# Will this change to a Trainium2 kernel pass its check?

The kernel runs 3 model parts in a row (falcon3, mt5d, qwen306) on the 8 cores of one Trainium2 chip. It is written with Tile and Bass and kept as a source tree under src/, which a build step joins into one file. The check builds it, runs it in the instruction-level simulator with the race detector on, and compares the outputs with a reference. The source before the change passes.

## The change

~~~diff
--- a/src/mt5d/cross.py
+++ b/src/mt5d/cross.py
@@ -74,6 +74,7 @@
     product = lambda i, tiles, n: out.product(k, out.side_by_side(k.bank[BANKS[i]], n, PARTS[i][0][0]), w, mix, tiles, 24 * PARTS[i][1], n, first=False)
     k.P.wait(*p.w_in["wo"], *p.w_in["wcq"])
     full = [k.P.up(product(u, PARTS[u][0], 144)) for u in range(3)]
+    p.mix_arrived = full[0]
     h_in, kept, sq = [], [], []
     for u in range(3):
         h_in.append(stream(k, u, full[u]))
--- a/src/qwen306/qkv.py
+++ b/src/qwen306/qkv.py
@@ -5,7 +5,8 @@
 def take_x(k, A):
     p = k.q
     b = k.bank[A]
-    k.V.wait(added(k, b[:, 0:96], lambda s: k.m.next_in[:, s, :]))
+    p.x_arrived = added(k, b[:, 0:96], lambda s: k.m.next_in[:, s, :])
+    k.V.wait(p.x_arrived)
     k.dve.tensor_copy(p.x0[:, 0:6, :], b[:, 0:96].rearrange("p (i n) -> p i n", i=6))
     p.x_in = k.V.up(k.dve.tensor_copy(p.x0[:, 6:8, :], b[:, 0:32].rearrange("p (i n) -> p i n", i=2)))
     p.norm.begin(p.x0[:], "qwen306_g_a", p.x_in, p.h)
--- a/src/schedule.py
+++ b/src/schedule.py
@@ -41,7 +41,7 @@
     for t in range(2):
         with Section(k):
             if t == 0:
-                k.w.hold_sent(p.mix[0])
+                k.w.hold_sent(p.mix[1])
                 load.gate_up(k, 0, "up", 0, 1)
             wo.run(k, t)
         wo.send(k, t)
@@ -52,7 +52,7 @@
     wo.send_squares(k)
     wo.send_residual(k)
     with Section(k):
-        k.w.hold_sent(p.x1g[0])
+        k.w.hold_sent(p.x1g[1])
         k.w.depth = 4
         load.gate_up(k, 0, "up", 1, 2)
         load.gate_up(k, 1)
@@ -65,6 +65,7 @@
         down.first(k)
         down.product(k, (4, 5))
         m_load.self_attention(k, lambda i: load.down(k, 1, 4, ((0,), (1,), (2, 3))[i]))
+        load.down(k, 2, 4)
     down.send(k)
 def mt5d(k):
     p = k.m
@@ -80,20 +81,13 @@
     with Section(k):
         k.w.hold(p.norm.factors(k.bank[5]))
         m_load.cross_attention(k)
+        m_load.head_rows(k, "co")
         down.product(k, (9,))
     qkv.send_factors(k)
     with Section(k):
         down.product(k, (7, 10))
     with Section(k):
         m_attention.run(k)
-        k.w.hold(p.mix_in)
-        m_load.head_rows(k, "co")
-        q_load.keys(k, 0, 4)
-        m_load.paired(k, "gate", "w_gate")
-        m_load.paired(k, "up", "w_up")
-        load.down(k, 2, 4)
-        q_load.keys(k, 4, 8)
-        m_load.plain(k, "down", "w_down")
     m_attention.send(k)
     down.send_rest(k, 0, 160)
     with Section(k):
@@ -107,9 +101,14 @@
         q_qkv.gains(k)
     with Section(k):
         cross.run(k)
-        k.w.hold(*out.parts(k, "wco", (0, 1, 2, 5)))
+        k.w.hold(p.mix_arrived)
+        q_load.keys(k, 0, 4)
+        m_load.paired(k, "gate", "w_gate")
+        m_load.paired(k, "up", "w_up")
+        m_load.plain(k, "down", "w_down")
+        q_load.keys(k, 4, 8)
         q_load.front(k, "q")
-        q_load.front(k, "kv")
+        out.parts(k, "wco", (0, 1, 2, 5))
     out.send(k)
     with Section(k):
         k.turner.run(k, 7, (4, 6, 7))
@@ -121,16 +120,14 @@
     qkv.send(k, p.h)
     with Section(k):
         k.w.hold(p.norm.factors(k.bank[6]))
-        q_load.values(k, 0, 2)
+        q_load.front(k, "kv")
         tables(k, GELU)
         down.product(k, (14, 15))
     qkv.send_factors(k)
     with Section(k):
         k.turner.run(k, 6, (4, 5, 7))
     with Section(k):
-        k.w.hold(m_ffn.run(k))
-        q_load.values(k, 2, 8)
-        q_load.rest(k)
+        m_ffn.run(k)
     m_ffn.send_next(k)
     out.send(k)
 def qwen306(k):
@@ -141,6 +138,9 @@
     down.send_rest(k, 160, 368)
     with Section(k):
         q_qkv.take_x(k, 4)
+        k.w.hold(p.x_arrived)
+        q_load.values(k, 0, 8)
+        q_load.rest(k)
         warm(k, 7, 4)
         q_qkv.run(k, 4, 5, 6, 3)
         warm(k, 7, 5)
~~~

## Review

The diff moves weight loads between sections and changes several holds. What does src/schedule.py look like before the change, and in what order do the sections and holds stand?

~~~text
$ cat -n src/schedule.py | sed -n '1,80p'
1	from src.common.consts import Consts
2	from src.common.exchange import Exchange
3	from src.common.kernel import Kernel
4	from src.common.lines import Section
5	from src.common.norms import Columns
6	from src.common.warm import warm
7	from src.falcon3 import attention, down, ffn, front, load, plan, reduce, wo
8	from src.mt5d import attention as m_attention, config as m_config, cross, ffn as m_ffn, load as m_load, memory, out, plan as m_plan, qkv, reduce as m_reduce
9	from src.qwen306 import attention as q_attention, cache, config as q_config, ffn as q_ffn, load as q_load, plan as q_plan, qkv as q_qkv
10	LN_EXP, SILU, GELU = "natural_log_exp_and_others", "silu_and_others", "gelu_apprx_tanh_and_others"
11	def tables(k, name):
12	    k.act.preload_act_table_set(name)
13	def falcon3(k):
14	    p = k.f
15	    with Section(k):
16	        tables(k, LN_EXP)
17	        k.w.depth = 6
18	        load.x(k)
19	        k.c.make(k)
20	        load.gain(k)
21	        load.turn_rows(k)
22	        k.c.load(k)
23	        k.rank = k.pool.partition_id()
24	        load.own_x(k)
25	        k.c.load_core(k)
26	        load.qkv(k)
27	        k.sp_rank = k.sp.partition_id()
28	        k.head = k.sp_rank % m_config.ACTIVE
29	        load.wo(k)
30	        load.gate_up(k, 0, "gate")
31	        k.c.make_rest(k)
32	        front.run(k)
33	    attention.send(k, 0)
34	    with Section(k):
35	        attention.second(k)
36	    attention.send(k, 1)
37	    with Section(k):
38	        k.c.turn_cols(k, k.bank[6])
39	        front.own_x(k)
40	        warm(k, 4, 11)
41	    for t in range(2):
42	        with Section(k):
43	            if t == 0:
44	                k.w.hold_sent(p.mix[0])
45	                load.gate_up(k, 0, "up", 0, 1)
46	            wo.run(k, t)
47	        wo.send(k, t)
48	    with Section(k):
49	        wo.squares(k)
50	        wo.residual(k)
51	        warm(k, 4, 14)
52	    wo.send_squares(k)
53	    wo.send_residual(k)
54	    with Section(k):
55	        k.w.hold_sent(p.x1g[0])
56	        k.w.depth = 4
57	        load.gate_up(k, 0, "up", 1, 2)
58	        load.gate_up(k, 1)
59	        ffn.start(k)
60	        for group in (2, 3):
61	            load.gate_up(k, group)
62	        load.down(k, 0, 4)
63	        k.w.depth = 6
64	        ffn.finish(k, lambda: tables(k, SILU))
65	        down.first(k)
66	        down.product(k, (4, 5))
67	        m_load.self_attention(k, lambda i: load.down(k, 1, 4, ((0,), (1,), (2, 3))[i]))
68	    down.send(k)
69	def mt5d(k):
70	    p = k.m
71	    with Section(k):
72	        qkv.gained(k, ("wq", "wk", "wv"), "mt5d_g_a")
73	        down.others(k, 6)
74	        down.product(k, (6,))
75	    with Section(k):
76	        tables(k, LN_EXP)
77	        p.norm.square(p.y0[:], reduce.add_up(k, 0, 4))
78	        down.product(k, (8,), by_dve=True)
79	    qkv.send(k, p.y0)
80	    with Section(k):
~~~

Lines 1 to 80 gave the order of the falcon3 sections, with hold_sent on p.mix[0] and p.x1g[0]. What order of sections and holds do the mt5d and qwen306 parts have?

~~~text
$ cat -n src/schedule.py | sed -n '80,159p'
80	    with Section(k):
81	        k.w.hold(p.norm.factors(k.bank[5]))
82	        m_load.cross_attention(k)
83	        down.product(k, (9,))
84	    qkv.send_factors(k)
85	    with Section(k):
86	        down.product(k, (7, 10))
87	    with Section(k):
88	        m_attention.run(k)
89	        k.w.hold(p.mix_in)
90	        m_load.head_rows(k, "co")
91	        q_load.keys(k, 0, 4)
92	        m_load.paired(k, "gate", "w_gate")
93	        m_load.paired(k, "up", "w_up")
94	        load.down(k, 2, 4)
95	        q_load.keys(k, 4, 8)
96	        m_load.plain(k, "down", "w_down")
97	    m_attention.send(k)
98	    down.send_rest(k, 0, 160)
99	    with Section(k):
100	        qkv.gained(k, ("wcq",), "mt5d_g_c")
101	        cross.residual(k)
102	        memory.turn(k, range(5), (3, 4, 5, 6, 3))
103	        memory.keys(k, (4, 5))
104	        memory.take_values(k, 6, 4, 5, memory.values(k, 6, 4, 5), k.V, k.dve.tensor_copy)
105	        reduce.copy(k)
106	        q_attention.zeros(k)
107	        q_qkv.gains(k)
108	    with Section(k):
109	        cross.run(k)
110	        k.w.hold(*out.parts(k, "wco", (0, 1, 2, 5)))
111	        q_load.front(k, "q")
112	        q_load.front(k, "kv")
113	    out.send(k)
114	    with Section(k):
115	        k.turner.run(k, 7, (4, 6, 7))
116	        down.product(k, (11, 12))
117	    with Section(k):
118	        out.take(k, 5, p.x[:])
119	        p.norm.begin(p.x[:], "mt5d_g_m", p.x_in, p.h)
120	        down.product(k, (13,), by_dve=True)
121	    qkv.send(k, p.h)
122	    with Section(k):
123	        k.w.hold(p.norm.factors(k.bank[6]))
124	        q_load.values(k, 0, 2)
125	        tables(k, GELU)
126	        down.product(k, (14, 15))
127	    qkv.send_factors(k)
128	    with Section(k):
129	        k.turner.run(k, 6, (4, 5, 7))
130	    with Section(k):
131	        k.w.hold(m_ffn.run(k))
132	        q_load.values(k, 2, 8)
133	        q_load.rest(k)
134	    m_ffn.send_next(k)
135	    out.send(k)
136	def qwen306(k):
137	    p = k.q
138	    with Section(k):
139	        tables(k, LN_EXP)
140	        k.turner.run(k, 3, (4, 5, 6))
141	    down.send_rest(k, 160, 368)
142	    with Section(k):
143	        q_qkv.take_x(k, 4)
144	        warm(k, 7, 4)
145	        q_qkv.run(k, 4, 5, 6, 3)
146	        warm(k, 7, 5)
147	        q_attention.scores(k, 4, 5, 6)
148	        warm(k, 7, 7)
149	        q_attention.turned(k, 4, 5, 6)
150	        q_attention.mixed(k, 4)
151	        q_ffn.parts(k, p.wo, p.mix, 2, 2, p.part[0], p.mix_in, p.w_in["wo"])
152	    q_ffn.send(k, p.sum1, p.part[0])
153	    with Section(k):
154	        k.w.hold_sent(p.part[0])
155	        q_load.plain(k, "down", "w_down")
156	        m_reduce.run(k, (3, 4))
157	        reduce.rows(k, (5, 6), reduce.add_up(k, 1, 1))
158	    y0_in = reduce.send(k)
159	    y1_in = m_reduce.send(k)
~~~

Where are hold, hold_sent and depth of the weight queue defined and used in src/?

~~~text
$ grep -rnE 'hold_sent|def hold|\.w\.hold|w\.depth|\.depth|hold\(' src
src/schedule.py:17:        k.w.depth = 6
src/schedule.py:44:                k.w.hold_sent(p.mix[0])
src/schedule.py:55:        k.w.hold_sent(p.x1g[0])
src/schedule.py:56:        k.w.depth = 4
src/schedule.py:63:        k.w.depth = 6
src/schedule.py:81:        k.w.hold(p.norm.factors(k.bank[5]))
src/schedule.py:89:        k.w.hold(p.mix_in)
src/schedule.py:110:        k.w.hold(*out.parts(k, "wco", (0, 1, 2, 5)))
src/schedule.py:123:        k.w.hold(p.norm.factors(k.bank[6]))
src/schedule.py:131:        k.w.hold(m_ffn.run(k))
src/schedule.py:154:        k.w.hold_sent(p.part[0])
src/common/stream.py:7:        self.depth, self.marks, self.held = 4, [], []
src/common/stream.py:11:        if len(self.marks) >= self.depth:
src/common/stream.py:12:            self.line.wait(self.marks[-self.depth])
src/common/stream.py:19:    def hold(self, *marks):
src/common/stream.py:21:    def hold_sent(self, tensor):
~~~

The hold functions stand in src/common/stream.py at lines 19 and 21, with the depth test at line 11 and its wait at line 12. How does the stream issue loads and apply held marks?

~~~text
$ cat -n src/common/stream.py | sed -n '1,50p'
1	from src.common.lines import Counter
2	DEPTH = 6
3	class Stream:
4	    def __init__(self, k):
5	        self.k, self.line = k, k.S
6	        self.slots = [Counter(k, f"w{i}") for i in range(DEPTH)]
7	        self.depth, self.marks, self.held = 4, [], []
8	    def load(self, tensor, dst, src):
9	        slot = self.slots[len(self.marks) % DEPTH]
10	        self.line.wait((slot, slot.n))
11	        if len(self.marks) >= self.depth:
12	            self.line.wait(self.marks[-self.depth])
13	        mark = slot.up(self.line.eng.dma_start(out=dst, in_=src), 16, self.line)
14	        self.marks.append(mark)
15	        for touched in ((tensor.name, True), *self.held):
16	            self.k.section.touch(mark, *touched)
17	        self.held = []
18	        return mark
19	    def hold(self, *marks):
20	        self.line.wait(*marks)
21	    def hold_sent(self, tensor):
22	        sp = self.line.eng
23	        sp.clobber_nop([sp.lower_ap(tensor[:])])
24	        self.held.append((tensor.name, True))
25	class Batch:
26	    def __init__(self, k, name, line):
27	        self.k, self.count, self.tensors, self.line = k, Counter(k, name), set(), line
28	    def load(self, tensor, dst, src):
29	        self.count.up(self.line.eng.dma_start(out=dst, in_=src), 16, self.line)
30	        self.tensors.add(tensor.name)
31	    def close(self):
32	        mark = (self.count, self.count.n)
33	        for name in self.tensors:
34	            self.k.section.touch(mark, name, True)
35	        return mark
~~~

Stream.load waits on its slot's latest count and the mark that stands depth loads back; hold waits on the S line, and hold_sent issues a clobber_nop on the tensor and passes the name to one touch. What do Section, Counter and touch in src/common/lines.py order, both inside and between sections?

~~~text
$ cat -n src/common/lines.py | sed -n '1,80p'
1	class Counter:
2	    def __init__(self, k, name):
3	        self.k, self.sem, self.n, self.base, self.clocks = k, k.tc.alloc_semaphore(name), 0, 0, {}
4	        k.counters.append(self)
5	    def up(self, ins, by=1, line=None):
6	        ins.then_inc(self.sem, by)
7	        self.n += by
8	        self.clocks[self.n] = dict(line.seen)
9	        return self, self.n
10	def implies(mark, other):
11	    (who, n), (c, m) = mark, other
12	    return n >= m if who is c else who.clocks[n].get(c, 0) >= m
13	class Line(Counter):
14	    def __init__(self, k, eng, name):
15	        super().__init__(k, name)
16	        self.eng, self.seen, self.name, self.open = eng, {}, name, set()
17	    def up(self, ins):
18	        mark = super().up(ins, 1, self)
19	        for touched in self.open:
20	            self.k.section.touch(mark, *touched)
21	        self.open = set()
22	        return mark
23	    def wait(self, *marks):
24	        for m in marks:
25	            if m is None:
26	                continue
27	            who, n = m
28	            if n > who.base and n > self.seen.get(who, 0):
29	                self.eng.wait_ge(who.sem, n - who.base)
30	                for c, v in (*who.clocks[n].items(), (who, n)):
31	                    self.seen[c] = max(v, self.seen.get(c, 0))
32	class Engine:
33	    def __init__(self, line):
34	        self.line = line
35	    def __getattr__(self, name):
36	        method, line = getattr(self.line.eng, name), self.line
37	        def call(*args, **kw):
38	            named = (("out" if i == 0 else "", a) for i, a in enumerate(args))
39	            for key, a in (*named, *kw.items()):
40	                if hasattr(a, "tensor"):
41	                    line.open.add((a.tensor.name, key in ("out", "accum_out")))
42	            return method(*args, **kw)
43	        return call
44	class Section:
45	    def __init__(self, k):
46	        self.k, self.done, self.last = k, {}, {}
47	    def __enter__(self):
48	        for c in self.k.counters:
49	            c.base = c.n
50	        self.body = self.k.tc.tile_critical(done=self.done)
51	        self.body.__enter__()
52	        self.k.section = self
53	        return self
54	    def touch(self, mark, name, writes):
55	        who, n = mark
56	        self.last.setdefault((name, writes), {})[who] = n
57	    def marks(self, name):
58	        found = dict(self.last.get((name, True), {}))
59	        if not (found and name in self.k.arena.constants):
60	            for who, n in self.last.get((name, False), {}).items():
61	                found[who] = max(n, found.get(who, 0))
62	        found = list(found.items())
63	        return [m for m in found if not any(implies(o, m) for o in found if o is not m)]
64	    def __exit__(self, *exc):
65	        if exc[0] is None:
66	            for c in self.k.counters:
67	                if c.n > c.base:
68	                    self.done[c.sem, c.n - c.base] = []
69	                assert not getattr(c, "open", None), f"{c.name}: no mark behind the uses of {c.open}"
70	            for name in dict.fromkeys(name for name, _ in self.last):
71	                for who, n in self.marks(name):
72	                    self.done.setdefault((who.sem, n - who.base), []).append(self.k.arena.tensors[name][:])
73	        self.k.section = None
74	        return self.body.__exit__(*exc)
~~~

lines.py showed that a wait on a mark from a closed section is skipped (line 28) and that done lists per tensor marks for Tile. Open hazards: the co rows load earlier, and keys, the kv part of front, values and rest load elsewhere. Where do the mt5d tiles lie, and with which live spans?

~~~text
$ cat -n src/mt5d/plan.py | sed -n '1,80p'
1	from src.common.arena import BF16, F32
2	from src.common.stages import F_DOWN, F_DOWN2, F_FFN, F_FFN2, F_FRONT, M_CO, M_CROSS, M_FFN, M_MID, M_OUT, M_QKV, M_SELF, Q_ATT, Q_QKV
3	from src.mt5d.config import KEYS
4	class Plan:
5	    def __init__(self, a):
6	        self.w_in = {}
7	        A = a.region("A", 24, 15)
8	        self.mem = A.take("m_mem", [128, 5, 768], BF16, (F_DOWN, M_CROSS))
9	        self.memT = A.take("m_memT", [128, 6, 640], BF16, (F_DOWN, M_CROSS))
10	        A = a.region("A")
11	        self.wo = A.take("m_wo", [128, 6, 768], BF16, (F_FFN, M_CROSS))
12	        self.xs = A.take("m_xs", [128, 6, 192], F32, (M_MID, M_CROSS))
13	        self.xsq = a.region("A", 45.75).take("m_xsq", [128, 6, 192], BF16, (M_MID, M_CROSS))
14	        self.xh = a.region("E", 8).take("m_xh", [128, 6, 192], BF16, (M_MID, M_CROSS))
15	        D = a.region("D")
16	        for n in ("wck", "wcv", "wq", "wk", "wv", "wcq"):
17	            setattr(self, n, D.take("m_" + n, [128, 6, 128], BF16, (F_FRONT, M_CROSS)))
18	        self.wco = D.take("m_wco", [128, 768], BF16, (F_FRONT, M_CO))
19	        self.ck = D.take("m_ck", [128, 640], BF16, (F_FRONT, M_CROSS))
20	        self.cv = D.take("m_cv", [128, 5, 128], BF16, (F_FRONT, M_CROSS))
21	        B = a.region("B0")
22	        self.gate = B.take("m_gate", [128, 6, 256], BF16, (F_FFN2, M_FFN))
23	        self.up = B.take("m_up", [128, 6, 256], BF16, (F_FFN2, M_FFN))
24	        self.down = B.take("m_down", [128, 2, 768], BF16, (F_FFN2, M_FFN))
25	        self.h_all = B.take("m_h_all", [128, 8, 144], BF16, (M_QKV, M_FFN))
26	        self.r_all = B.take("m_r_all", [128, 8, 24], F32, (M_QKV, M_FFN))
27	        self.mix_all = B.take("m_mix_all", [128, 8, 192], BF16, (M_SELF, M_CROSS))
28	        self.part_in = B.take("m_part_in", [128, 8, 144], BF16, (M_SELF, Q_ATT))
29	        self.next_in = B.take("m_next_in", [128, 8, 96], BF16, (M_FFN, Q_QKV))
30	        self.part = B.take("m_part", [128, 8, 6, 24], BF16, (M_SELF, Q_ATT))
31	        self.next = B.take("m_next", [128, 6, 16], BF16, (M_FFN, Q_ATT))
32	        self.hid = B.take("m_hid", [128, 2, 192], BF16, (M_FFN, M_FFN))
33	        self.l_g, self.l_act = B.take("m_l_g", [128, 64], F32, (M_FFN, M_FFN)), B.take("m_l_act", [128, 32], F32, (M_FFN, M_FFN))
34	        self.l_hid = B.take("m_l_hid", [128, 2, 16], BF16, (M_FFN, M_FFN))
35	        self.g = [B.take(f"m_g{i}", [128, 2, 192], F32, (M_FFN, M_FFN)) for i in range(2)]
36	        self.act = [B.take(f"m_act{i}", [128, 192], F32, (M_FFN, M_FFN)) for i in range(2)]
37	        self.y1T = B.take("m_y1T", [128, 6, 24], BF16, (M_OUT, Q_ATT))
38	        self.y1r = B.take("m_y1r", [24, 768], BF16, (M_OUT, Q_ATT))
39	        S = a.region("S", 4, 4)
40	        live = (F_DOWN2, Q_ATT)
41	        self.y0 = S.take("m_y0", [128, 6, 24], BF16, live)
42	        self.x = S.take("m_x", [128, 6, 24], F32, live)
43	        self.h = S.take("m_h", [128, 6, 24], BF16, live)
44	        self.sq = S.take("m_sq", [128, 6, 24], BF16, live)
45	        self.r = S.take("m_r", [128, 24], F32, live)
46	        self.small = S.take("m_small", [128, 16], F32, live)
47	        self.qk = S.take("m_qk", [128, 2, 192], BF16, live)
48	        self.mix = S.take("m_mix", [128, 192], BF16, live)
49	        self.inv = S.take("m_inv", [128, 192], F32, live)
50	        self.memT_in, self.cv_in = [], []
51	        S = a.region("S", 13, 8)
52	        self.vT = S.take("m_vT", [128, 192], BF16, (M_QKV, M_SELF))
53	        self.v = S.take("m_v", [128, 2, 128], BF16, (M_QKV, M_SELF))
54	        self.p = [S.take(f"m_p{g}", [128, n], BF16, (M_SELF, M_SELF)) for g, n in enumerate(KEYS)]
55	        self.pT = [S.take(f"m_pT{g}", [128, -(-n // 128), 128], BF16, (M_SELF, M_SELF)) for g, n in enumerate(KEYS)]
56	        S = a.region("S", 13, 8)
57	        self.cp = [S.take(f"m_cp{g}", [128, 640], BF16, (M_CROSS, M_CROSS)) for g in range(3)]
58	        self.cpT = [S.take(f"m_cpT{g}", [128, 5, 128], BF16, (M_CROSS, M_CROSS)) for g in range(3)]
~~~

Where do the qwen306 tiles lie, and with which live spans?

~~~text
$ cat -n src/qwen306/plan.py | sed -n '1,80p'
1	from src.common.arena import BF16, F32
2	from src.common.stages import F_FFN2, M_CO, M_FFN, Q_ATT, Q_FFN, Q_OUT, Q_QKV
3	class Plan:
4	    def __init__(self, a):
5	        self.w_in = {}
6	        B = a.region("B1")
7	        self.v_past, self.k_rows = ([B.take(f"q_{n}{h}", [128, 2, 4, 128], BF16, (F_FFN2 + 1, last)) for h in range(8)]
8	                                    for n, last in (("v_past", Q_ATT), ("k_rows", Q_QKV)))
9	        self.kT = a.region("A", 24).take("q_kT", [128, 16, 512], BF16, (M_CO, Q_ATT))
10	        C = a.region("C")
11	        self.gate, self.up = (C.take("q_" + n, [128, 8, 384], BF16, (M_FFN, Q_FFN)) for n in ("gate", "up"))
12	        self.sum1 = a.region("X").take("q_sum1", [128, 8, 128], BF16, (M_CO, Q_OUT))
13	        self.sum2 = a.region("B0", 29.5).take("q_sum2", [128, 8, 128], BF16, (M_CO, Q_OUT))
14	        A = a.region("A")
15	        late = (M_CO, Q_OUT)
16	        self.wq = A.take("q_wq", [128, 8, 256], BF16, late)
17	        self.wk = A.take("q_wk", [128, 8, 128], BF16, late)
18	        self.wv = A.take("q_wv", [128, 8, 128], BF16, late)
19	        self.wo = A.take("q_wo", [128, 2, 1024], BF16, late)
20	        self.down = A.take("q_down", [128, 3, 1024], BF16, late)
21	        E = a.region("E", 0, 8)
22	        live = (M_CO, Q_OUT)
23	        self.qpad = E.take("q_qpad", [128, 16, 32], BF16, live)
24	        self.qrow = E.take("q_qrow", [128, 4, 32], BF16, live)
25	        self.x = E.take("q_x", [128, 8, 16], F32, live)
26	        self.x0 = E.take("q_x0", [128, 8, 16], BF16, live)
27	        self.h = E.take("q_h", [128, 8, 16], BF16, live)
28	        self.sq = E.take("q_sq", [128, 8, 16], BF16, live)
29	        self.r = E.take("q_r", [128, 16], F32, live)
30	        self.col = E.take("q_col", [16, 1], F32, live)
31	        self.u, self.usq, self.ur, self.t, self.gain, self.gain_cos = (
32	            E.take("q_" + n, [128, 48], F32, live) for n in ("u", "usq", "ur", "t", "gain", "gain_cos"))
33	        self.inv = E.take("q_inv", [128, 32], F32, live)
34	        self.k = E.take("q_k", [128, 16], BF16, live)
35	        self.v = E.take("q_v", [16, 128], BF16, live)
36	        self.s2 = E.take("q_s2", [128, 16], F32, live)
37	        self.small = E.take("q_small", [128, 8], F32, live)
38	        self.p = E.take("q_p", [128, 528], BF16, live)
39	        self.pT = E.take("q_pT", [128, 5, 32], BF16, live)
40	        self.mix = E.take("q_mix", [128, 2, 16], BF16, live)
41	        self.part = [E.take(f"q_part{i}", [128, 128], BF16, live) for i in range(2)]
42	        self.g = E.take("q_g", [128, 2, 48], F32, live)
43	        self.act = E.take("q_act", [128, 48], F32, live)
44	        self.hid = E.take("q_hid", [128, 3, 16], BF16, live)
45	        S = a.region("S", 13, 5)
46	        self.y2T = S.take("q_y2T", [128, 8, 16], BF16, (Q_FFN, Q_OUT))
47	        self.y2r = S.take("q_y2r", [16, 1024], BF16, (Q_FFN, Q_OUT))
~~~

The plans put m_wo at A from 0 (6*768*2 = 9216 bytes, until M_CROSS) and q_wq at A 0 (8*256*2 = 4096 bytes, from M_CO). Hazards: q_wq over m_wo behind only mix_arrived; same-section reads of late loads; blocking holds. Which products read m_wo in cross.py, around full[0]?

~~~text
$ cat -n src/mt5d/cross.py | sed -n '1,80p'
1	from src.common import norms, softmax
2	from src.common.kernel import ACT, ALU, X, ds
3	from src.mt5d import attention, memory, out
4	from src.mt5d.config import DIM, GROUPS, HALVES, OWN, SCALE
5	PARTS = (((0, 1), 0, 6), ((2, 3), 0, 6), ((4, 5), 0, 6), (tuple(range(6)), 6, 2))
6	BANKS = (0, 1, 2, 7)
7	R, MINUS = 12, 14
8	def part(i):
9	    tiles, core, n = PARTS[i]
10	    return slice(tiles[0], tiles[-1] + 1), slice(24 * core, 24 * core + 24 * n)
11	def residual(k):
12	    for (tiles, core, n), bank in zip(PARTS, BANKS):
13	        for i in tiles:
14	            at = 24 * n * (i - tiles[0])
15	            mm = k.pe.matmul(k.bank[bank][:, at:at + 24 * n].rearrange("p (r n) -> p r n", r=n), k.c.ident[:],
16	                             k.m.h_all[:, core:core + n, 24 * i:24 * i + 24], start=i == tiles[0], stop=False, skip_group_check=True)
17	    k.P.up(mm)
18	def product_of(k, i):
19	    tiles, _, n = PARTS[i]
20	    return k.bank[BANKS[i]][:, 0:24 * n * len(tiles)].rearrange("p (i n) -> p i n", n=24 * n)
21	def stream(k, i, full):
22	    k.A.wait(full)
23	    return k.A.up(k.act.copy(k.m.xh[(slice(None), *part(i))], product_of(k, i)))
24	def keep(k, i, after):
25	    k.V.wait(after)
26	    return k.V.up(k.dve.tensor_copy(k.m.xs[(slice(None), *part(i))], product_of(k, i)))
27	def squares(k, i, h_in):
28	    at = (slice(None), *part(i))
29	    k.A.wait(h_in)
30	    return k.A.up(k.act.activation(k.m.xsq[at], k.m.xh[at], ACT.Square))
31	def own(k, after):
32	    k.G.wait(*after)
33	    k.m.x_in = k.G.up(k.pool.tensor_copy(k.m.x[:], k.m.xs[:, :, ds(k.rank * OWN, OWN)]))
34	def q(k, t, bank, tiles):
35	    p = k.m
36	    lo, n = HALVES[t]
37	    for j in tiles:
38	        mm = k.pe.matmul(bank[:, 0:n], p.wcq[:, j, :], p.xh[:, j, lo:lo + n], start=j == 0, stop=j == 5)
39	    return mm
40	def sums(k, t, bank, after):
41	    p = k.m
42	    lo, n = HALVES[t]
43	    k.P.wait(*after)
44	    for row in range(0, 128, n):
45	        for j in range(6):
46	            mm = k.pe.matmul(bank[row:row + n, 0:1], p.xsq[:, j, lo:lo + n], k.c.ones[:, 0:1], start=j == 0, stop=j == 5)
47	    return k.P.up(mm)
48	def scores(k, g):
49	    p = k.m
50	    for head, token, n, row in GROUPS[g]:
51	        half = slice(64 * head, 64 * head + 64)
52	        for bank, lo, hi in ((g, 0, 512), (3 + g, 512, 640)):
53	            mm = k.pe.matmul(k.bank[bank][row:row + n, 0:hi - lo], p.qk[half, 0, token:token + n], p.ck[half, lo:hi], start=True, stop=True)
54	    return k.P.up(mm)
55	def maxima(k, g, full, factor):
56	    p = k.m
57	    m, m2, r, minus = (p.small[:, i:i + 1] for i in (g, 3 + g, R + g // 2, MINUS + g // 2))
58	    k.V.wait(full)
59	    k.dve.reduce_max(m, k.bank[g][:], X)
60	    last = k.V.up(k.dve.reduce_max(m2, k.bank[3 + g][:, 0:128], X))
61	    if g != 1:
62	        k.V.wait(factor)
63	        last = k.V.up(k.dve.tensor_scalar(minus, r, -1.0, None, ALU.mult))
64	    k.V.wait(last)
65	    return k.V.up(k.dve.scalar_tensor_tensor(m, m, m2, minus, ALU.max, ALU.mult))
66	def exps(k, g, ready):
67	    p = k.m
68	    m, scale = (p.small[:, i:i + 1] for i in (g, R + g // 2))
69	    softmax.exps(k, p.cp[g][:, 0:512], k.bank[g][:], m, scale, ready)
70	    return softmax.exps(k, p.cp[g][:, 512:640], k.bank[3 + g][:, 0:128], m, scale, ready)
71	def run(k):
72	    p = k.m
73	    mix, w = p.mix_all, p.wo
74	    product = lambda i, tiles, n: out.product(k, out.side_by_side(k.bank[BANKS[i]], n, PARTS[i][0][0]), w, mix, tiles, 24 * PARTS[i][1], n, first=False)
75	    k.P.wait(*p.w_in["wo"], *p.w_in["wcq"])
76	    full = [k.P.up(product(u, PARTS[u][0], 144)) for u in range(3)]
77	    h_in, kept, sq = [], [], []
78	    for u in range(3):
79	        h_in.append(stream(k, u, full[u]))
80	        kept.append(keep(k, u, h_in[u]))
~~~

What do q_load.keys, front, values and rest write, and does any of them wait for another mark?

~~~text
$ cat -n src/qwen306/load.py | sed -n '1,70p'
1	def paired(k, name, source):
2	    dst = getattr(k.q, name)
3	    src = k.ins["qwen306_" + source].rearrange("(c p m) n -> p c (m n)", p=128, m=2)
4	    k.q.w_in[name] = [k.w.load(dst, dst[:].rearrange("p (c m) n -> p c (m n)", m=2), src)]
5	def plain(k, name, source):
6	    dst = getattr(k.q, name)
7	    k.q.w_in[name] = [k.w.load(dst, dst[:], k.ins["qwen306_" + source].rearrange("(k p) n -> p k n", p=128))]
8	def past(k, name, source, lo, hi):
9	    src = k.ins[source].rearrange("b o (p t) d -> p (b o) (t d)", p=128)
10	    for h in range(lo, hi):
11	        dst = getattr(k.q, name)[h]
12	        mark = k.w.load(dst, dst[:].rearrange("p b t d -> p b (t d)"), src[:, 2 * h:2 * h + 2, :])
13	        k.q.w_in.setdefault(name, []).append(mark)
14	def keys(k, lo, hi):
15	    past(k, "k_rows", "qwen306_k_past", lo, hi)
16	def front(k, names):
17	    for n in names:
18	        paired(k, "w" + n, "w_" + n)
19	def values(k, lo, hi):
20	    past(k, "v_past", "qwen306_v_past", lo, hi)
21	def rest(k):
22	    plain(k, "wo", "w_o")
23	    paired(k, "gate", "w_gate")
24	    paired(k, "up", "w_up")
~~~

What does out.parts read and return, and does it issue a wait on the S line?

~~~text
$ cat -n src/mt5d/out.py | sed -n '1,70p'
1	from src.common.kernel import ACT, ALU
2	from src.common.products import added
3	from src.common.tokens import pairs
4	def product(k, out, w, mix, tiles, lo, n, first=True):
5	    for i in tiles:
6	        for c in range(6):
7	            mm = k.pe.matmul(out(i), w[:, c, pairs(i)], mix[:, c, lo:lo + n], start=first and i == tiles[0] and c == 0, stop=c == 5,
8	                             skip_group_check=True)
9	    return mm
10	def side_by_side(bank, n, first=0):
11	    return lambda i: bank[:, n * (i - first):n * (i - first) + n]
12	def parts(k, name, banks):
13	    p, last = k.m, {}
14	    w, flag = getattr(p, name), k.c.core[:, 0:1]
15	    k.P.wait(p.mix_in, *p.w_in[name])
16	    for tiles, bank, line in zip(((0, 1), (2, 3), (4,), (5,)), banks, (k.V, k.A, k.V, k.A)):
17	        for i in tiles:
18	            mm = k.pe.matmul(k.bank[bank][:, 192 * (i % 2):192 * (i % 2) + 192], w[:, pairs(i)], p.mix[:], start=i == tiles[0], stop=True,
19	                             skip_group_check=True)
20	        line.wait(k.P.up(mm))
21	        for i in tiles:
22	            out, src = p.part[:, :, i, :], k.bank[bank][:, 192 * (i % 2):192 * (i % 2) + 192].rearrange("p (s n) -> p s n", s=8)
23	            if line is k.V:
24	                last[line] = k.V.up(k.dve.tensor_scalar(out, src, flag, None, ALU.mult))
25	            else:
26	                last[line] = k.A.up(k.act.activation(out, src, ACT.Copy, scale=flag))
27	    return last.values()
28	def send(k):
29	    k.x.scatter(k.m.part_in[:], k.m.part[:].rearrange("p s i n -> p s (i n)"), "R p S f -> S p R f")
30	def take(k, bank, x):
31	    p = k.m
32	    k.V.wait(added(k, k.bank[bank][:, 0:144], lambda s: p.part_in[:, s, :]))
33	    p.x_in = k.V.up(k.dve.tensor_tensor(p.x[:], k.bank[bank][:, 0:144].rearrange("p (i n) -> p i n", i=6), x, ALU.add))
~~~

load.py and out.py showed no extra S wait in front or parts, and cross.py line 76 marks three products that read m_wo in turn. What follows line 80 in cross.run, in particular any further read of m_wo or m_xs and any S wait?

~~~text
$ cat -n src/mt5d/cross.py | sed -n '76,130p'
76	    full = [k.P.up(product(u, PARTS[u][0], 144)) for u in range(3)]
77	    h_in, kept, sq = [], [], []
78	    for u in range(3):
79	        h_in.append(stream(k, u, full[u]))
80	        kept.append(keep(k, u, h_in[u]))
81	        if u < 2:
82	            sq.append(squares(k, u, h_in[u]))
83	    k.P.wait(h_in[1])
84	    q(k, 0, k.bank[6], range(4))
85	    product(3, (0, 1, 2), 48)
86	    k.P.wait(h_in[2])
87	    q_in = k.P.up(q(k, 0, k.bank[6], (4, 5)))
88	    full = k.P.up(product(3, (3, 4, 5), 48))
89	    sq.append(squares(k, 2, h_in[2]))
90	    k.A.wait(q_in)
91	    q_in = k.A.up(k.act.activation(p.qk[:, 0, 0:128], k.bank[6][:, 0:128], ACT.Copy, scale=SCALE))
92	    factor = norms.rsqrt(k, p.small[:, R:R + 1], k.bank[5][:, 0:1], DIM, sums(k, 0, k.bank[5], sq))
93	    h_in.append(stream(k, 3, full))
94	    late = squares(k, 3, h_in[3])
95	    k.P.wait(q_in, *kept[:2])
96	    ready = [maxima(k, 0, scores(k, 0), factor)]
97	    kept.append(keep(k, 3, h_in[3]))
98	    second = scores(k, 1)
99	    memory.values(k, 6, 0, 2)
100	    k.P.wait(kept[3])
101	    q_in = k.P.up(q(k, 1, k.bank[7], range(6)))
102	    ready.append(maxima(k, 1, second, factor))
103	    k.V.wait(q_in)
104	    q_in = k.V.up(k.dve.tensor_scalar(p.qk[:, 0, 128:192], k.bank[7][:, 0:64], SCALE, None, ALU.mult))
105	    read, factor = norms.power(k, p.small[:, R + 1:R + 2], k.bank[5][:, 0:1], DIM, sums(k, 1, k.bank[5], [late, factor]))
106	    values = memory.values(k, 6, 2, 4, 256)
107	    k.P.wait(q_in, read, kept[2])
108	    ready.append(maxima(k, 2, scores(k, 2), factor))
109	    memory.take_values(k, 6, 0, 4, values, k.V, k.dve.tensor_copy)
110	    own(k, kept)
111	    done = [exps(k, g, ready[g]) for g in range(3)]
112	    turn = lambda g: attention.turned(k, p.cp[g], p.cpT[g], [(g, 0, k.V, k.dve.tensor_copy)] + [(3 + g, 2, k.A, k.act.copy)] * (g == 2), done[g])
113	    weigh = lambda g: attention.weighed(k, g, p.cv, p.cpT[g], 640, turns[g])
114	    turns = [turn(0), turn(1)]
115	    k.P.wait(*p.cv_in)
116	    weighs = [weigh(0)]
117	    turns.append(turn(2))
118	    weighs += [weigh(1), weigh(2)]
119	    for t in range(2):
120	        attention.divided(k, t, *weighs[t + 1])
~~~

Lines 83 to 88 of cross.py read m_wo again after full[0]. For the hold on x_arrived: what does products.py, which out.py imports at line 2, do in added, and where is its last mark raised, the one that take_x gets?

~~~text
$ cat -n src/common/products.py | sed -n '1,40p'
1	from src.common.tokens import pairs
2	def plain(i):
3	    return slice(128 * i, 128 * i + 128)
4	def columns(k, bank, w, src, tiles, depth, tokens, how=pairs, at=0):
5	    for i in range(tiles):
6	        for j in range(depth):
7	            mm = k.pe.matmul(bank[:, at + tokens * i:at + tokens * i + tokens], w[:, j, how(i)], src[:, j, :],
8	                             start=at == 0 and i == 0 and j == 0, stop=j == depth - 1, skip_group_check=True)
9	    return k.P.up(mm)
10	def added(k, out, parts, last=None, first=True):
11	    for s in range(8):
12	        mm = k.pe.matmul(out, k.c.ident[:], parts(s), start=first and s == 0, stop=s == 7 and last is None, skip_group_check=not first)
13	    if last is not None:
14	        mm = k.pe.matmul(out, k.c.ident[:], last, start=False, stop=True, skip_group_check=not first)
15	    return k.P.up(mm)
~~~

products.py showed added ending in a P mark. Whether simulated time can hide a race stays open. Which outcome does the check print for the changed kernel, given that q_wq is loaded over m_wo behind full[0] alone?

## Verdict

1. The change loads wco and down part 2 earlier, keys, values, kv and rest later, and takes mix[1] and x1g[1] for hold_sent.
2. Earlier load of wco: m_wco has its own place in D (mt5d/plan.py 15-20), and its load stays in an earlier section than its reader, out.parts.
3. x_arrived is a P mark raised in its own section (products.py 15), so that hold should not block.
4. Decisive: q_wq takes A bytes 0 to 4096, m_wo takes 0 to 9216. Both are used in the section of cross.run.
5. Before, S held for out.parts' last marks, behind the whole attention. Now the hold there is on full[0].
6. Products 1 and 2 (cross.py 76) and product 3 (lines 85 and 88) read m_wo afterwards on PE. Stream.load adds only waits for loads. Nothing orders the q_wq DMA after those reads.
7. Open: whether elapsed time could hide it. Result: data race.

Forecast: data race.

## The check

~~~text
tile_stack_falcon3_mt5d_qwen306.py: 41 modules, 1866 lines
E   concourse.bass_interp.WorkerRaceCondition: Worker process crashed during simulation: 1 (exit code 1), 2 (exit code 1), 3 (exit code 1), 4 (exit code 1), 5 (exit code 1), 6 (exit code 1), 7 (exit code 1), 8 (exit code 1)
E   Worker 1 raised bass_rust.RaceCondition: Single-core race (core 0)
E   WRITE(timed_kernel/q_wq_254) without proper synchronization with prior op READ(timed_kernel/m_wo_177) which is PE instruction #1067, but this WRITE is only synchronized with PE instructions through #1038. The current op is SDMA packets on HWDGE queue of SP (qSPDynamicHW) engines 0,1,2,3,4,5,6,7,8,9,10,11,12,13,14,15 (#55 on engine 0).
E   Prior Instruction I-2090 :  PE Matmult out=[dt.float32@bank7_set:[[512, 128], [1, 48]]] in=[dt.bfloat16@timed_kernel/m_mix_all_195_set+144:[[1536, 128], [1, 48]], dt.bfloat16@timed_kernel/m_wo_177_set:[[4608, 128], [2, 128]]] start_tensor_calc=False stop_tensor_calc=False tile_size=(128, 128) tile_position=(0, 0)  layer=timed_kernel
E   Current Instruction I-2345 :  SP DMACopy wait:S[w1]>=144 out=[dt.bfloat16@timed_kernel/q_wq_254_set:[[2048, 128], [512, 4], [1, 512]]] in=[dt.bfloat16@qwen306_w_q_set:[[512, 128], [65536, 4], [1, 512]]] queue=qSPDynamicHW mode=Copy oob_is_err=True cce_op=AluOpType.bypass single_packet=False ant_dge_precooked=True  update:S[w1]+=16 layer=timed_kernel
E   Prior READ AP: PhysicalAccessPattern(ap=[[4608, 128], [2, 128]], offset=0, dtype=dt.bfloat16, dynamic_ap_info=None, memref='timed_kernel/m_wo_177', memsetref='timed_kernel/m_wo_177_set', shape_register=None, bass_ap=None)
E   Current WRITE AP: PhysicalAccessPattern(ap=[[2048, 128], [512, 4], [1, 512]], offset=0, dtype=dt.bfloat16, dynamic_ap_info=None, memref='timed_kernel/q_wq_254', memsetref='timed_kernel/q_wq_254_set', shape_register=None, bass_ap=None)
E   Shadow view of prior READ:1316
E   Shadow view of current WRITE:1496
E   Prior Instruction Traceback:
E     File "test_sim_stack_falcon3_mt5d_qwen306.py", line 1161, in test_tile_stack_falcon3_mt5d_qwen306
E       _rtest()
E     File "test_sim_stack_falcon3_mt5d_qwen306.py", line 867, in test_tile_stack_falcon3_mt5d_qwen306
E       _ret = tile_stack_falcon3_mt5d_qwen306_kernel(tc, ins, outs)
E     File "src/main.py:6, in tile_stack_falcon3_mt5d_qwen306_kernel
E       schedule__run(tc, ins, outs)
E     File "src/schedule.py:192, in schedule__run
E       schedule__mt5d(k)
E     File "src/schedule.py:103, in schedule__mt5d
E       mt5d_cross__run(k)
E     File "src/mt5d/cross.py:86, in mt5d_cross__run
E       product(3, (0, 1, 2), 48)
E     File "src/mt5d/cross.py:74, in <lambda>
E       product = lambda i, tiles, n: mt5d_out__product(k, mt5d_out__side_by_side(k.bank[mt5d_cross__BANKS[i]], n, mt5d_cross__PARTS[i][0][0]), w, mix, tiles, 24 * mt5d_cross__PARTS[i][1], n, first=False)
E     File "src/mt5d/out.py:7, in mt5d_out__product
E       mm = k.pe.matmul(out(i), w[:, c, common_tokens__pairs(i)], mix[:, c, lo:lo + n], start=first and i == tiles[0] and c == 0, stop=c == 5,
E     File "src/common/lines.py:42, in call
E       return method(*args, **kw)
E   Current Instruction Traceback:
E     File "test_sim_stack_falcon3_mt5d_qwen306.py", line 1161, in test_tile_stack_falcon3_mt5d_qwen306
E       _rtest()
E     File "test_sim_stack_falcon3_mt5d_qwen306.py", line 867, in test_tile_stack_falcon3_mt5d_qwen306
E       _ret = tile_stack_falcon3_mt5d_qwen306_kernel(tc, ins, outs)
E     File "src/main.py:6, in tile_stack_falcon3_mt5d_qwen306_kernel
E       schedule__run(tc, ins, outs)
E     File "src/schedule.py:192, in schedule__run
E       schedule__mt5d(k)
E     File "src/schedule.py:110, in schedule__mt5d
E       qwen306_load__front(k, "q")
E     File "src/qwen306/load.py:18, in qwen306_load__front
...
E     File "src/common/stream.py:13, in load
E       mark = slot.up(self.line.eng.dma_start(out=dst, in_=src), 16, self.line)
E   caused by RuntimeError: in instruction I-2345: OpDebugInfo(OpDebugInfoData { op_name: None, tensorizer_id: None, filename: Some("tile_stack_falcon3_mt5d_qwen306.py"), lineno: Some(134), bass_funcname: Some("common_stream__Stream.load"), kernel_name: Some("test_tile_stack_falcon3_mt5d_qwen306:timed_kernel"), 
E   (The other workers' errors are in this exception's `raised`, and on stderr.)
1 failed
~~~

## Finding the cause

The check printed a data race: the q_wq write on SP against the m_wo read of product(3, (0, 1, 2), 48) at src/mt5d/cross.py line 86. The cure lets S wait for the mark of the last product before q_load.front(k, "q"). Does the kernel pass with that wait, or does another race appear?

The message names WRITE(q_wq_254), issued on SP by q_load.front(k, "q") at src/schedule.py line 110, against READ(m_wo_177) by PE instruction 1067, while the write is ordered behind PE only through 1038. q_wq takes A bytes 0 to 4096 and m_wo bytes 0 to 9216. The change replaced the hold on out.parts' marks by k.w.hold(p.mix_arrived), where mix_arrived is full[0], the mark behind the first of the products. Products 1 and 2 and the two calls of product 3 read m_wo after that mark, the last one in product(3, (3, 4, 5), 48). Stream.load adds waits for earlier loads, and Tile puts no wait between two instructions of one tile_critical body (docs/trainium-docs/programming-models/02-tile.md, Critical sections), so q_wq is written with those reads unordered.

~~~diff
--- a/src/mt5d/cross.py
+++ b/src/mt5d/cross.py
@@ -87,6 +87,7 @@
     k.P.wait(h_in[2])
     q_in = k.P.up(q(k, 0, k.bank[6], (4, 5)))
     full = k.P.up(product(3, (3, 4, 5), 48))
+    p.wo_read = full
     sq.append(squares(k, 2, h_in[2]))
     k.A.wait(q_in)
     q_in = k.A.up(k.act.activation(p.qk[:, 0, 0:128], k.bank[6][:, 0:128], ACT.Copy, scale=SCALE))
--- a/src/schedule.py
+++ b/src/schedule.py
@@ -107,6 +107,7 @@
         m_load.paired(k, "up", "w_up")
         m_load.plain(k, "down", "w_down")
         q_load.keys(k, 4, 8)
+        k.w.hold(p.wo_read)
         q_load.front(k, "q")
         out.parts(k, "wco", (0, 1, 2, 5))
     out.send(k)
~~~

The check likely passes: S waits for the P mark behind the last m_wo product, the loads of keys, gate, up and down still start behind mix_arrived, and P waits for none of these loads in that section, so no cycle should form.

~~~text
tile_stack_falcon3_mt5d_qwen306.py: 41 modules, 1868 lines
Relative error of output 0 in the simulator: 4.505e-03
Relative error of output 1 in the simulator: 7.315e-03
Relative error of output 2 in the simulator: 7.254e-03
1 passed
~~~

The fix was run again with one part left out at a time (lines of the changed kernel):
- src/mt5d/cross.py:90: needed; without it: E   AttributeError: 'mt5d_plan__Plan' object has no attribute 'wo_read'
- src/schedule.py:110: needed; without it: E   concourse.bass_interp.WorkerRaceCondition: Worker process crashed during simulation: 1 (exit code 1), 2 (exit code 1), 3 (exit code 1), 4 (exit code 1), 5 (exit code 1), 6 (exit code 1), 7 (exit c

## Why

In src/schedule.py the change places q_load.front(k, "q") behind k.w.hold(p.mix_arrived). That mark is full[0], raised behind the first product of src/mt5d/cross.py line 76. The tiles m_wo and q_wq both start at offset 0 of region A, and later products in that section still read m_wo. The check raised RaceCondition: the q_wq write on the SP queue was synchronized with PE instructions only through #1038, while the m_wo read at cross.py line 86 was #1067. With a hold on wo_read, the mark behind product(3, (3, 4, 5), 48), the kernel passed; without that hold it ended in WorkerRaceCondition again.

In these runs the load of q_wq over m_wo raced behind the first product's mark and passed behind a mark raised after the last m_wo product in the same section.

Read before the verdict: src/schedule.py:1-80, src/schedule.py:80-159, src/common/stream.py:1-50, src/common/lines.py:1-80, src/mt5d/plan.py:1-80, src/qwen306/plan.py:1-80, src/mt5d/cross.py:1-80, src/qwen306/load.py:1-70, src/mt5d/out.py:1-70, src/mt5d/cross.py:76-130, src/common/products.py:1-40.
